# Will this change to a Trainium2 kernel pass its check?

The kernel runs 3 model parts in a row (internvit, dcn, santa) on the 8 cores of one Trainium2 chip. It is written with Tile and Bass and kept as a source tree under src/, which a build step joins into one file. The check builds it, runs it in the instruction-level simulator with the race detector on, and compares the outputs with a reference. The source before the change passes.

## The change

~~~diff
--- a/src/dcn/finish.py
+++ b/src/dcn/finish.py
@@ -49,10 +49,12 @@
         f.finish(t, p.y1, k.c.ident)
         f.finish(z, p.h2all, d.bn, d.bd3, k.stream.slot("d23"))
         keep(k, f, p, s.every1["A"], m)
-def run_rows(k, d, s, i, pair):
-    p = d.parts[i]
-    with k.flows.section("dcn_rows_" + p.name) as f:
-        if i == 1:
-            k.nc.scalar.preload_act_table_set(LOG_EXP)
-        f.finish(rows(k, f, d, p, [pair[:, b, :] for b in range(2)], s.every1[p.name]), pair, k.c.eps5)
+def run_others(k, d, s):
+    pp = k.arena.pp
+    with k.flows.section("dcn_rows") as f:
+        k.nc.scalar.preload_act_table_set(LOG_EXP)
+        c = rows(k, f, d, d.parts[2], [pp[3][:, 0, :]], s.every1["C"])
+        b = rows(k, f, d, d.parts[1], [pp[2][:, i, :] for i in range(2)], s.every1["B"])
+        f.finish(c, pp[3])
+        f.finish(b, pp[2], k.c.eps5)
 
--- a/src/internvit/enter.py
+++ b/src/internvit/enter.py
@@ -10,7 +10,6 @@
         k.stream.issue(f, "d1")
         turn, proj = Turn(k, f, v), Project(k, f, v)
         vbank = [pp[2][:, i, :].rearrange("p (b c) -> p b c", b=4) for i in range(2)]
-        proj.scale_weights()
         turn.block(2)
         turn.block(3)
         proj.lift()
@@ -61,7 +60,6 @@
         f.finish(proj.done[0, 1, 1], v.rsb)
         f.finish(proj.done["v", 1], v.rscol)
         f.finish(proj.const, v.head, v.tail, k.c.rest, k.c.turn)
-        f.finish(proj.scaled, v.gain, v.wraw)
         f.finish(turned, v.cols1, v.cols1b)
         f.finish(att.rowed, v.mneg, v.ws, v.pk1, k.c.ones, k.c.neg)
 
--- a/src/internvit/ln1.py
+++ b/src/internvit/ln1.py
@@ -18,11 +18,11 @@
     k.nc.scalar.preload_act_table_set(LOG_EXP)
     f.finish(k.late.load(f, f.act, k.sems.late), v.pk1)
     quarter(0)
-    k.spid = k.nc.sync.partition_id()
-    xl = f.load(f.sp, k.sems.own[0], v.xl[:], x[bass.ds(k.spid * P, P), :])
     weights = [f.load(f.sp, k.sems.w[b], v.wraw[:, b], ins[cfg.N + "w_" + n].rearrange("(p j) c -> p j c", p=P)) for b, n in enumerate("qkv")]
     for mark in weights:
         f.finish(mark, v.wraw)
+    k.spid = k.nc.sync.partition_id()
+    xl = f.load(f.sp, k.sems.own[0], v.xl[:], x[bass.ds(k.spid * P, P), :])
     for i in range(1, 4):
         quarter(i)
     pairs = x[0:384, :].rearrange("(n t) c -> t n c", t=2)
@@ -34,18 +34,23 @@
     with k.flows.section("vit_padding") as f:
         f.finish(f.dve.tick(k.nc.vector.memset(v.srall[:], 0.0)), v.srall)
         f.finish(f.dve.tick(k.nc.vector.memset(v.lift[:], 0.0)), v.lift)
-def statistics(k, v, between):
+def statistics(k, v, prepare):
     nc, c, pp = k.nc, k.c, k.arena.pp
     with k.flows.section("vit_statistics") as f:
         xl, e, weights = start_loads(k, f, v)
         fixed_parts(k, f, v)
         warm(k, pp[1][:, 0, :], 16)
+        turn = Turn(k, f, v)
+        f.pe.wait(v.loaded[0])
+        turn.block(0)
+        turn.block(1)
+        warm(k, pp[1][:, 0, :], 24)
         m = f.dve.tick(nc.vector.memset(v.bsel[:], 0.0))
         f.dve.wait(m, e)
         nc.vector.tensor_copy(v.gain[:], v.gb[:, 0, :])
-        m = f.dve.tick(nc.vector.tensor_copy(v.bsel[:, :, 3:6], v.gb[:, 1, :].unsqueeze(2).broadcast_to([P, cfg.KB, 3])))
-        f.finish(m, v.bsel, v.gain, v.gb, v.brow)
-        bsel = m
+        bsel = f.dve.tick(nc.vector.tensor_copy(v.bsel[:, :, 3:6], v.gb[:, 1, :].unsqueeze(2).broadcast_to([P, cfg.KB, 3])))
+        f.finish(bsel, v.bsel, v.gain, v.gb, v.brow)
+        prepare(f, bsel, *weights)
         f.dve.wait(statistics_of(k, f, v.st6, v.xl, 2, xl))
         m = aggregate(k, f, [v.mr[:, 0:2]], [v.st6[:]])
         f.act.wait(m)
@@ -58,12 +63,6 @@
         nc.vector.tensor_copy(v.t9[:, :, 2], v.mr[:])
         f.dve.wait(m)
         m = f.dve.tick(nc.vector.tensor_sub(v.t9[:, :, 1], v.mr[:], v.t9[:, :, 0]))
-        turn = Turn(k, f, v)
-        f.pe.wait(v.loaded[0])
-        turn.block(0)
-        turn.block(1)
-        warm(k, pp[1][:, 0, :], 24)
-        between(f, bsel, *weights)
         f.pe.wait(m)
         out = pp[2][0:ROWS, 0, 0:P]
         t = f.pe.tick(nc.tensor.matmul(out, v.t9[:].rearrange("p a b -> p (a b)"), c.ident[:], start=True, stop=True))
--- a/src/internvit/qkv.py
+++ b/src/internvit/qkv.py
@@ -1,16 +1,23 @@
 from src.internvit import config as cfg
 from src.internvit.ln1 import ROWS
 from src.common.pe import accumulate
-from src.common.types import ALU, P
+from src.common.types import ACT, ALU, P
 def lift_rows(k):
     return k.arena.pp[2][0:ROWS, 1, 0:384]
-def bias_rows(k, f, v, *ready):
+def prepare(k, f, v, bsel, *weights):
     nc, c, out = k.nc, k.c, lift_rows(k)
-    f.pe.wait(*ready)
+    f.pe.wait(bsel, *weights)
     for j in range(cfg.KB):
         nc.tensor.matmul(out, v.bsel[:, j, :], v.wraw[:, :, j, :], start=j == 0, stop=False)
     m = f.pe.tick(nc.tensor.matmul(out, c.pos[0:1, :], v.brow[0:1, :, :], start=False, stop=False))
     f.finish(m, v.wraw, v.bsel, v.brow, c.pos, k.arena.pp[2])
+    f.act.wait(bsel, *weights)
+    f.dve.wait(*weights)
+    for j in range(4):
+        a = nc.scalar.activation(v.ws[:, :, j, :], v.wraw[:, :, j, :], ACT.Identity, scale=v.gain[:, j : j + 1])
+        d = nc.vector.tensor_scalar(v.ws[:, :, 4 + j, :], v.wraw[:, :, 4 + j, :], v.gain[:, 4 + j : 5 + j], None, ALU.mult)
+    for m in (f.act.tick(a), f.dve.tick(d)):
+        f.finish(m, v.ws, v.wraw, v.gain)
 class Project:
     def __init__(self, k, f, v):
         self.k, self.f, self.v, self.done = k, f, v, {}
@@ -18,14 +25,8 @@
         self.halves = [rows[:, cfg.HALF * h : cfg.HALF * (h + 1)].rearrange("p (n t) -> p t n", t=2) for h in range(2)]
     def rows(self, half, b):
         return self.halves[half][:, b // 2, P * (b % 2) : P * (b % 2) + P]
-    def scale_weights(self):
-        f, v, nc = self.f, self.v, self.k.nc
-        for j in range(cfg.KB):
-            ins = nc.vector.tensor_scalar(v.ws[:, :, j, :], v.wraw[:, :, j, :], v.gain[:, j : j + 1], None, ALU.mult)
-        self.scaled = f.dve.tick(ins)
     def lift(self):
         f, v, nc, c, out = self.f, self.v, self.k.nc, self.k.c, lift_rows(self.k)
-        f.pe.wait(self.scaled)
         for j in range(cfg.KB):
             ins = nc.tensor.matmul(out, c.neg[:], v.ws[:, :, j, :], start=False, stop=j == cfg.KB - 1)
         m = f.pe.tick(ins)
@@ -48,7 +49,7 @@
     def heads(self, i, half, bank, xt, blocks=range(cfg.KB)):
         f, v, nc = self.f, self.v, self.k.nc
         s = slice(half * cfg.HALF, (half + 1) * cfg.HALF)
-        f.pe.wait(self.scaled, *xt)
+        f.pe.wait(*xt)
         for j in blocks:
             nc.tensor.matmul(bank, v.ws[:, i, j, :], v.xnT[:, j, s], start=j == 0, stop=False)
     def close(self, i, half, bank):
@@ -63,7 +64,7 @@
             self.done[i, half, h] = f.dve.tick(ins)
     def values(self, half, bank, xt, part):
         f, v, nc = self.f, self.v, self.k.nc
-        f.pe.wait(self.scaled, *xt, self.const)
+        f.pe.wait(*xt, self.const)
         for b in (2 * part, 2 * part + 1):
             p = half * 4 + b
             terms = [(v.xnT[:, j, p * P : (p + 1) * P], v.ws[:, 2, j, :]) for j in range(cfg.KB)]
--- a/src/santa/mlp.py
+++ b/src/santa/mlp.py
@@ -23,7 +23,7 @@
         f.pe.wait(c.summed)
         banks = [pp[i // 2][:, i % 2, :].rearrange("p (m q) -> p m q", m=2) for i in range(4)]
         hid = up(k, f, s, norm, banks, statistics, keep)
-        k.stream.issue(f, "sd3", norm.h[2])
+        k.stream.issue(f, "sd3", norm.h[6])
         blocks = s.yall[:].rearrange("p r m t -> p (r m) t")
         for i in range(2):
             m = f.dve.tick(nc.vector.tensor_copy(s.res[:, i : i + 1, :], blocks[:, bass.ds(k.pid + 8 * i, 1), :]))
--- a/src/schedule.py
+++ b/src/schedule.py
@@ -18,7 +18,7 @@
         internvit(k, line, v, m, d, s, att)
         tokens(k, line, m, d, s, dcn(k, line, m, d, s))
 def internvit(k, line, v, m, d, s, att):
-    ln1.statistics(k, v, lambda f, *ready: qkv.bias_rows(k, f, v, *ready))
+    ln1.statistics(k, v, lambda f, *ready: qkv.prepare(k, f, v, *ready))
     line.gather(v.srall[0 : ln1.ROWS], v.sr[0 : ln1.ROWS], "R p c -> S p R c")
     enter.run(k, v, att)
     enter.to_owners(line, v.mixa, v.gotA)
@@ -78,16 +78,15 @@
     vmlp.total_b(k, m)
     smlp.own_rows(k, s, m)
     line.to_first(own_rows(s, m, "B"))
-    finish.run_rows(k, d, s, 1, k.arena.pp[0])
-    line.to_first(rows(s, b))
-    for what in ("1A", "0A", "0B", "1B"):
+    for what in ("1A", "0A", "0B"):
         store(k, s, what)
     smlp.run_down(k, s)
     line.swap(s.got0, s.part0, "R p s t -> s p R t")
     line.swap(s.got1, s.part1, "R p s t -> s p R t")
-    finish.run_rows(k, d, s, 2, k.arena.pp[2])
-    line.to_first(rows(s, c))
-    store(k, s, "1C")
+    finish.run_others(k, d, s)
+    for p in (c, b):
+        line.to_first(rows(s, p))
+        store(k, s, "1" + p.name)
     for i in range(2):
         reduce(k, s, i)
         y2 = ((s.every2a[i], P, s.y2a[i]), (s.every2b[i], 64, s.y2b[i]))
~~~

## Review

The diff moves weight scaling into the statistics section, merges two DCN row sections, moves an own-rows load behind the weights, and changes the stream slot mark for sd3. Which files does src/ hold?

~~~text
$ wc -l src/*
    1 src/NAME
  206 src/build.py
   35 src/common/arena.py
   37 src/common/consts.py
   64 src/common/exchange.py
   49 src/common/flow.py
   17 src/common/kernel.py
   30 src/common/norm.py
   30 src/common/params.py
   18 src/common/pe.py
   29 src/common/stream.py
    9 src/common/types.py
    7 src/dcn/config.py
   75 src/dcn/cross0.py
   87 src/dcn/cross1.py
   57 src/dcn/finish.py
   12 src/dcn/parts.py
   41 src/dcn/plan.py
   16 src/dcn/rows.py
   21 src/dcn/weights.py
  103 src/internvit/attend.py
   17 src/internvit/config.py
   66 src/internvit/enter.py
   31 src/internvit/feed.py
   41 src/internvit/half_b.py
  102 src/internvit/ln1.py
   96 src/internvit/mlp.py
   53 src/internvit/norm2.py
   66 src/internvit/plan.py
   77 src/internvit/qkv.py
   23 src/main.py
   24 src/outputs.py
    8 src/santa/config.py
   35 src/santa/down.py
   46 src/santa/mlp.py
   29 src/santa/plan.py
   52 src/santa/up.py
   96 src/schedule.py
   35 src/setup.py
 1841 total
~~~

The listing shows src/internvit/ln1.py at 102 lines; the diff changes it in three hunks. Which waits and marks order its loads, statistics and the call named between?

~~~text
$ cat -n src/internvit/ln1.py | sed -n '1,80p'
1	import concourse.bass as bass
2	from src.internvit import config as cfg
3	from src.common.norm import aggregate
4	from src.common.norm import statistics as statistics_of
5	from src.common.pe import warm
6	from src.common.types import ACT, LOG_EXP, P
7	ROWS = 9
8	DVE_COPIES = (3, 5)
9	def start_loads(k, f, v):
10	    ins, x, v.loaded = k.ins, k.ins[cfg.N + "x"], []
11	    def quarter(i):
12	        v.loaded.append(f.load(f.sp, k.sems.x[i], v.xs[i][:], x[256 * i : 256 * i + 256, :].rearrange("(p t) c -> p t c", t=2)))
13	        f.finish(v.loaded[i], v.xs[i])
14	    for i, n in enumerate(("g_a", "b_a")):
15	        f.load(f.act, k.sems.early, v.gb[:, i, :], ins[cfg.N + n].rearrange("(p j) -> p j", p=P))
16	    for b, n in enumerate("qkv"):
17	        e = f.load(f.act, k.sems.early, v.brow[0:1, b, :], ins[cfg.N + "b_" + n].rearrange("(o c) -> o c", o=1))
18	    k.nc.scalar.preload_act_table_set(LOG_EXP)
19	    f.finish(k.late.load(f, f.act, k.sems.late), v.pk1)
20	    quarter(0)
21	    k.spid = k.nc.sync.partition_id()
22	    xl = f.load(f.sp, k.sems.own[0], v.xl[:], x[bass.ds(k.spid * P, P), :])
23	    weights = [f.load(f.sp, k.sems.w[b], v.wraw[:, b], ins[cfg.N + "w_" + n].rearrange("(p j) c -> p j c", p=P)) for b, n in enumerate("qkv")]
24	    for mark in weights:
25	        f.finish(mark, v.wraw)
26	    for i in range(1, 4):
27	        quarter(i)
28	    pairs = x[0:384, :].rearrange("(n t) c -> t n c", t=2)
29	    for at, n, rows in ((0, 24, pairs[1]), (24, 24, pairs[0]), (48, 16, x[384:512, :]), (64, 64, x[512:1024, :])):
30	        own = f.load(f.sp, k.sems.own[1], v.xo[at : at + n, :], rows[bass.ds(k.spid * n, n), :])
31	    f.finish(own, v.xo)
32	    return xl, e, weights
33	def padding(k, v):
34	    with k.flows.section("vit_padding") as f:
35	        f.finish(f.dve.tick(k.nc.vector.memset(v.srall[:], 0.0)), v.srall)
36	        f.finish(f.dve.tick(k.nc.vector.memset(v.lift[:], 0.0)), v.lift)
37	def statistics(k, v, between):
38	    nc, c, pp = k.nc, k.c, k.arena.pp
39	    with k.flows.section("vit_statistics") as f:
40	        xl, e, weights = start_loads(k, f, v)
41	        fixed_parts(k, f, v)
42	        warm(k, pp[1][:, 0, :], 16)
43	        m = f.dve.tick(nc.vector.memset(v.bsel[:], 0.0))
44	        f.dve.wait(m, e)
45	        nc.vector.tensor_copy(v.gain[:], v.gb[:, 0, :])
46	        m = f.dve.tick(nc.vector.tensor_copy(v.bsel[:, :, 3:6], v.gb[:, 1, :].unsqueeze(2).broadcast_to([P, cfg.KB, 3])))
47	        f.finish(m, v.bsel, v.gain, v.gb, v.brow)
48	        bsel = m
49	        f.dve.wait(statistics_of(k, f, v.st6, v.xl, 2, xl))
50	        m = aggregate(k, f, [v.mr[:, 0:2]], [v.st6[:]])
51	        f.act.wait(m)
52	        m = f.act.tick(nc.scalar.activation(v.lnv[:], v.mr[:, 1:2], ACT.Ln, bias=c.eps6[:]))
53	        f.act.wait(m)
54	        nc.scalar.activation(v.mr[:, 1:2], v.lnv[:], ACT.Exp, scale=0.5)
55	        m = f.act.tick(nc.scalar.activation(v.mr[:, 2:3], v.lnv[:], ACT.Exp, scale=-0.5))
56	        f.dve.wait(m)
57	        m = f.dve.tick(nc.vector.tensor_copy(v.t9[:, :, 0], v.mr[:]))
58	        nc.vector.tensor_copy(v.t9[:, :, 2], v.mr[:])
59	        f.dve.wait(m)
60	        m = f.dve.tick(nc.vector.tensor_sub(v.t9[:, :, 1], v.mr[:], v.t9[:, :, 0]))
61	        turn = Turn(k, f, v)
62	        f.pe.wait(v.loaded[0])
63	        turn.block(0)
64	        turn.block(1)
65	        warm(k, pp[1][:, 0, :], 24)
66	        between(f, bsel, *weights)
67	        f.pe.wait(m)
68	        out = pp[2][0:ROWS, 0, 0:P]
69	        t = f.pe.tick(nc.tensor.matmul(out, v.t9[:].rearrange("p a b -> p (a b)"), c.ident[:], start=True, stop=True))
70	        f.dve.wait(t)
71	        m = f.dve.tick(nc.vector.tensor_copy(v.sr[0:ROWS, :], out))
72	        f.finish(m, v.sr, v.mr, v.t9, v.lnv, v.xl, v.st6, c.eps6, pp[2])
73	        f.finish(t, c.ident, c.ones, pp[1])
74	        for b, pair in ((0, pp[0]), (1, pp[3])):
75	            f.finish(turn.out[b], v.xnT, pair)
76	def fixed_parts(k, f, v):
77	    parts = ((v.va[:, 0, :, 64:128], 1.0, ()), (v.va[:, 1, :, 0:64], 1.0, (v.va,)), (v.mneg[:], 0.0, (v.mneg,)))
78	    parts += ((v.ka[64:128, :, :], 0.0, ()), (v.qa[64:128, :, :], 0.0, (v.qa,)), (v.ka[64:65, :, :], 1.0, (v.ka,)))
79	    for part, value, tensors in parts:
80	        m = f.pool.tick(k.nc.gpsimd.memset(part, value))
~~~

The listing shows src/internvit/qkv.py at 77 lines. Which readers of v.ws and which uses of the mark scaled does it hold?

~~~text
$ cat -n src/internvit/qkv.py | sed -n '1,77p'
1	from src.internvit import config as cfg
2	from src.internvit.ln1 import ROWS
3	from src.common.pe import accumulate
4	from src.common.types import ALU, P
5	def lift_rows(k):
6	    return k.arena.pp[2][0:ROWS, 1, 0:384]
7	def bias_rows(k, f, v, *ready):
8	    nc, c, out = k.nc, k.c, lift_rows(k)
9	    f.pe.wait(*ready)
10	    for j in range(cfg.KB):
11	        nc.tensor.matmul(out, v.bsel[:, j, :], v.wraw[:, :, j, :], start=j == 0, stop=False)
12	    m = f.pe.tick(nc.tensor.matmul(out, c.pos[0:1, :], v.brow[0:1, :, :], start=False, stop=False))
13	    f.finish(m, v.wraw, v.bsel, v.brow, c.pos, k.arena.pp[2])
14	class Project:
15	    def __init__(self, k, f, v):
16	        self.k, self.f, self.v, self.done = k, f, v, {}
17	        rows = v.srall[:].rearrange("p r c -> p (r c)")
18	        self.halves = [rows[:, cfg.HALF * h : cfg.HALF * (h + 1)].rearrange("p (n t) -> p t n", t=2) for h in range(2)]
19	    def rows(self, half, b):
20	        return self.halves[half][:, b // 2, P * (b % 2) : P * (b % 2) + P]
21	    def scale_weights(self):
22	        f, v, nc = self.f, self.v, self.k.nc
23	        for j in range(cfg.KB):
24	            ins = nc.vector.tensor_scalar(v.ws[:, :, j, :], v.wraw[:, :, j, :], v.gain[:, j : j + 1], None, ALU.mult)
25	        self.scaled = f.dve.tick(ins)
26	    def lift(self):
27	        f, v, nc, c, out = self.f, self.v, self.k.nc, self.k.c, lift_rows(self.k)
28	        f.pe.wait(self.scaled)
29	        for j in range(cfg.KB):
30	            ins = nc.tensor.matmul(out, c.neg[:], v.ws[:, :, j, :], start=False, stop=j == cfg.KB - 1)
31	        m = f.pe.tick(ins)
32	        f.dve.wait(m)
33	        nc.vector.tensor_copy(v.head[0:ROWS, :], out)
34	        m = f.dve.tick(nc.vector.tensor_scalar(v.tail[0:ROWS, :], out, c.rest[0:ROWS, :], None, ALU.mult))
35	        f.dve.wait(m)
36	        self.const = f.dve.tick(nc.vector.scalar_tensor_tensor(v.lift[0:ROWS, :], v.head[0:ROWS, :], c.turn[0:ROWS, :], v.tail[0:ROWS, :], ALU.mult, ALU.add))
37	    def inverses(self, banks, columns):
38	        f, v, nc, c = self.f, self.v, self.k.nc, self.k.c
39	        for half in range(2):
40	            m = f.pe.tick(nc.tensor.matmul(banks[half], c.invs[:], self.halves[half], start=True, stop=True))
41	            f.act.wait(m)
42	            self.spreadable = f.act.tick(nc.scalar.copy(v.rsb[:, half, :], banks[half]))
43	        for b in range(8):
44	            ins = nc.tensor.matmul(columns[:, b : b + 1], self.rows(b // 4, b % 4), c.inv[:], start=True, stop=True)
45	        m = f.pe.tick(ins)
46	        f.dve.wait(m)
47	        self.columns = f.dve.tick(nc.vector.tensor_copy(v.rscol[:], columns[:, 0:8]))
48	    def heads(self, i, half, bank, xt, blocks=range(cfg.KB)):
49	        f, v, nc = self.f, self.v, self.k.nc
50	        s = slice(half * cfg.HALF, (half + 1) * cfg.HALF)
51	        f.pe.wait(self.scaled, *xt)
52	        for j in blocks:
53	            nc.tensor.matmul(bank, v.ws[:, i, j, :], v.xnT[:, j, s], start=j == 0, stop=False)
54	    def close(self, i, half, bank):
55	        f, v, nc = self.f, self.v, self.k.nc
56	        s = slice(half * cfg.HALF, (half + 1) * cfg.HALF)
57	        f.pe.wait(self.const)
58	        m = f.pe.tick(nc.tensor.matmul(bank, v.lift[:, P * i : P * (i + 1)], self.halves[half], start=False, stop=True))
59	        f.dve.wait(m, self.spreadable)
60	        for h in range(cfg.HEADS):
61	            a = slice(64 * h, 64 * h + 64)
62	            ins = nc.vector.scalar_tensor_tensor((v.qa, v.ka)[i][0:64, h, s], bank[a, :], (cfg.SCALE, 1.0)[i], v.rsb[a, half, :], ALU.mult, ALU.mult)
63	            self.done[i, half, h] = f.dve.tick(ins)
64	    def values(self, half, bank, xt, part):
65	        f, v, nc = self.f, self.v, self.k.nc
66	        f.pe.wait(self.scaled, *xt, self.const)
67	        for b in (2 * part, 2 * part + 1):
68	            p = half * 4 + b
69	            terms = [(v.xnT[:, j, p * P : (p + 1) * P], v.ws[:, 2, j, :]) for j in range(cfg.KB)]
70	            ins = accumulate(self.k, bank[:, b, :], terms + [(self.rows(half, b), v.lift[:, 2 * P :])])
71	        m = f.pe.tick(ins)
72	        if part:
73	            f.dve.wait(m, self.columns)
74	            for h in range(cfg.HEADS):
75	                c = slice(64 * h, 64 * h + 64)
76	                ins = nc.vector.tensor_mul(v.va[:, h, 4 * half : 4 * half + 4, c], bank[:, :, c], v.rscol[:, 4 * half : 4 * half + 4].unsqueeze(2).broadcast_to([P, 4, 64]))
77	            self.done["v", half] = f.dve.tick(ins)
~~~

The listing shows src/internvit/enter.py at 66 lines. What does it wait on before reading v.ws, and what does it finish at its end?

~~~text
$ cat -n src/internvit/enter.py | sed -n '1,66p'
1	from src.internvit.ln1 import Turn
2	from src.internvit.qkv import Project
3	from src.common.pe import warm
4	from src.common.types import BF16
5	def to_owners(line, mix, got):
6	    line.swap(got, mix[:].rearrange("p (s q) -> p s q", s=8), "R p s q -> s p R q")
7	def run(k, v, att):
8	    pp = k.arena.pp
9	    with k.flows.section("vit_attention") as f:
10	        k.stream.issue(f, "d1")
11	        turn, proj = Turn(k, f, v), Project(k, f, v)
12	        vbank = [pp[2][:, i, :].rearrange("p (b c) -> p b c", b=4) for i in range(2)]
13	        proj.scale_weights()
14	        turn.block(2)
15	        turn.block(3)
16	        proj.lift()
17	        turn.block(4)
18	        turn.block(5)
19	        xa = [turn.out[i] for i in range(2, 4)]
20	        kbank, qbank = pp[1][:, 0, :], pp[1][:, 1, :]
21	        proj.heads(1, 0, kbank, xa)
22	        turn.block(6)
23	        turn.block(7)
24	        xb = [turn.out[i] for i in range(4, 8)]
25	        proj.inverses([pp[2][:, i, :] for i in range(2)], qbank)
26	        proj.close(1, 0, kbank)
27	        f.pe.wait(proj.columns)
28	        proj.heads(0, 0, qbank, xa)
29	        proj.close(0, 0, qbank)
30	        f.pe.wait(proj.done[1, 0, 1])
31	        proj.heads(1, 1, kbank, xb)
32	        proj.close(1, 1, kbank)
33	        turned = k.late.turn(f, turn.out[7], pp[3][:, 1, :].bitcast(BF16))
34	        f.pe.wait(proj.spreadable)
35	        proj.values(0, vbank[0], xa, 0)
36	        att.max_unit(f, 0, 0, [proj.done[1, 0, 0], proj.done[0, 0, 0], proj.done[1, 1, 0], turn.out[6]])
37	        proj.values(0, vbank[0], xa, 1)
38	        att.max_unit(f, 0, 1, [turned])
39	        proj.values(1, vbank[1], xb, 0)
40	        proj.values(1, vbank[1], xb, 1)
41	        att.max_unit(f, 0, 2)
42	        att.max_unit(f, 0, 3)
43	        f.pe.wait(proj.done[0, 0, 1])
44	        proj.heads(0, 1, qbank, xb, range(4))
45	        f.pe.wait(proj.done["v", 1], proj.done["v", 0])
46	        warm(k, pp[2][:, 1, :], 4)
47	        att.max_row(f, 0)
48	        proj.heads(0, 1, qbank, xb, range(4, 8))
49	        proj.close(0, 1, qbank)
50	        projected = att.projected(f)
51	        att.mixfree = [proj.done[1, 1, 1], proj.done[0, 1, 1]]
52	        att.stage(f, 0, True)
53	        att.stage(f, 1, True, v.mixa)
54	        att.stage(f, 2, True, v.mixa)
55	        last = att.read[att.blocks - 1]
56	        f.finish(att.mixfree[1], v.mixa, v.rc)
57	        f.finish(att.exps[att.blocks - 1], pp[2])
58	        f.finish(att.row[3], v.qa, pp[0], pp[3])
59	        f.finish(last, pp[1], v.qa, v.ka, v.va, v.pT, k.c.ident)
60	        f.finish(projected, v.xnT, v.srall, v.lift, k.c.invs, k.c.inv)
61	        f.finish(proj.done[0, 1, 1], v.rsb)
62	        f.finish(proj.done["v", 1], v.rscol)
63	        f.finish(proj.const, v.head, v.tail, k.c.rest, k.c.turn)
64	        f.finish(proj.scaled, v.gain, v.wraw)
65	        f.finish(turned, v.cols1, v.cols1b)
66	        f.finish(att.rowed, v.mneg, v.ws, v.pk1, k.c.ones, k.c.neg)
~~~

The listing shows src/common/flow.py at 49 lines, which likely defines section, wait, tick and finish. How do these carry order within and between sections?

~~~text
$ cat -n src/common/flow.py | sed -n '1,49p'
1	from contextlib import contextmanager
2	ENGINES = ("pe", "act", "dve", "pool", "sp")
3	SETS = 3
4	class Lane:
5	    def __init__(self, eng, sem, section):
6	        self.eng, self.sem, self.section, self.n, self.seen = eng, sem, section, 0, {}
7	    def tick(self, ins):
8	        ins.then_inc(self.sem, 1)
9	        self.n += 1
10	        return (self.sem, self.n, self.section)
11	    def wait(self, *marks):
12	        for mark in marks:
13	            if mark is not None and mark[2] == self.section and self.seen.get(id(mark[0]), 0) < mark[1]:
14	                self.seen[id(mark[0])] = mark[1]
15	                self.eng.wait_ge(mark[0], mark[1])
16	class Flow:
17	    def __init__(self, done, lanes, section):
18	        self.done, self.lanes, self.section, self.loads = done, lanes, section, {}
19	        for name, lane in lanes.items():
20	            setattr(self, name, lane)
21	    def load(self, lane, sem, out, in_):
22	        lane.eng.dma_start(out=out, in_=in_).then_inc(sem, 16)
23	        self.loads[sem] = self.loads.get(sem, 0) + 16
24	        return (sem, self.loads[sem], self.section)
25	    def finish(self, mark, *tensors):
26	        self.done.setdefault(mark[:2], []).extend(t[:] for t in tensors)
27	    def end(self, *tensors, lanes=ENGINES):
28	        for name in lanes:
29	            if self.lanes[name].n:
30	                self.finish((self.lanes[name].sem, self.lanes[name].n), *tensors)
31	class Flows:
32	    def __init__(self, tc):
33	        nc = tc.nc
34	        self.tc, self.count = tc, 0
35	        self.engines = dict(pe=nc.tensor, act=nc.scalar, dve=nc.vector, pool=nc.gpsimd, sp=nc.sync)
36	        self.sems = [{e: tc.alloc_semaphore(f"{e}{i}") for e in ENGINES} for i in range(SETS)]
37	    @contextmanager
38	    def section(self, name):
39	        sems = self.sems[self.count % SETS]
40	        self.count += 1
41	        done = {}
42	        flow = Flow(done, {e: Lane(self.engines[e], sems[e], self.count) for e in ENGINES}, self.count)
43	        with self.tc.tile_critical(name=name, done=done):
44	            yield flow
45	            for lane in flow.lanes.values():
46	                if lane.n:
47	                    done.setdefault((lane.sem, lane.n), [])
48	            for sem, n in flow.loads.items():
49	                done.setdefault((sem, n), [])
~~~

Named hazards: DVE reads v.gain in prepare after waiting for weights but not bsel; ws read in vit_attention without scaled; pp[2], pp[3] in the merged rows section. How do the pages treat one engine reading its own earlier write?

~~~text
$ grep -rnE '[Ss]ame[- ]engine|own (earlier )?(write|output)|in.order|pipelin' docs
(library or docs, not printed)
~~~

The first part of src/internvit/ln1.py ended at line 80. What does Turn wait on, and which engine copies its blocks?

~~~text
$ cat -n src/internvit/ln1.py | sed -n '76,102p'
76	def fixed_parts(k, f, v):
77	    parts = ((v.va[:, 0, :, 64:128], 1.0, ()), (v.va[:, 1, :, 0:64], 1.0, (v.va,)), (v.mneg[:], 0.0, (v.mneg,)))
78	    parts += ((v.ka[64:128, :, :], 0.0, ()), (v.qa[64:128, :, :], 0.0, (v.qa,)), (v.ka[64:65, :, :], 1.0, (v.ka,)))
79	    for part, value, tensors in parts:
80	        m = f.pool.tick(k.nc.gpsimd.memset(part, value))
81	        f.pool.wait(m)
82	        f.finish(m, *tensors)
83	class Turn:
84	    def __init__(self, k, f, v):
85	        self.k, self.f, self.v = k, f, v
86	        self.banks = [k.arena.pp[i][:].rearrange("p b (k q) -> p (b k) q", k=4) for i in (0, 3)]
87	        self.turned, self.out = {}, {}
88	    def block(self, b):
89	        f, v, nc, k = self.f, self.v, self.k.nc, self.k
90	        i, t = b // 2, b % 2
91	        at = cfg.HALF * (i // 2) + 256 * t + P * (i % 2)
92	        bank = self.banks[b % 2]
93	        x = v.xs[i][:, t, :].rearrange("p (f j) -> p j f", j=cfg.KB)
94	        f.pe.wait(self.out.get(b - 2))
95	        for j in range(cfg.KB):
96	            ins = nc.tensor.matmul(bank[:, j, :], x[:, j, :], k.c.ident[:], start=True, stop=True)
97	        self.turned[b] = f.pe.tick(ins)
98	        lane, copy = (f.dve, nc.vector.tensor_copy) if b in DVE_COPIES else (f.act, nc.scalar.copy)
99	        lane.wait(self.turned[b])
100	        self.out[b] = lane.tick(copy(v.xnT[:, :, at : at + P], bank))
101	        if t:
102	            f.finish(self.turned[b], v.xs[i])
~~~

The merged function run_others calls rows and finish for parts B and C. What do run_a, keep and the old run_rows in src/dcn/finish.py do with banks and marks?

~~~text
$ cat -n src/dcn/finish.py | sed -n '1,57p'
1	from src.common.norm import aggregate, inverse_root
2	from src.common.pe import accumulate, blocks, turn
3	from src.common.types import ALU, BF16, LOG_EXP, P
4	def normalize(k, f, d, p):
5	    nc, r = k.nc, slice(0, p.rows)
6	    xp, mv, rs = p.xp[r], p.mv[r], p.rs[r]
7	    m = aggregate(k, f, [mv[:, b, :] for b in range(p.blocks)], [p.stall[r, :, b, :] for b in range(p.blocks)])
8	    root = inverse_root(k, f, rs, mv[:, :, 1], k.c.eps5[r], m)
9	    f.dve.wait(m)
10	    for b in range(p.blocks):
11	        ins = nc.vector.scalar_tensor_tensor(xp[:, b, :], xp[:, b, :], mv[:, b, 0:1], d.gn[r], ALU.subtract, ALU.mult)
12	    return f.dve.tick(ins), root
13	def deep(k, f, d, p, b, bank, ready, *free):
14	    w3, out, r = k.stream.view("d23", 1), bank[0 : p.rows, 0:256], slice(0, p.rows)
15	    f.pe.wait(*free)
16	    biases = [(k.c.ident[:, r], t[:]) for t in (d.bn, d.bd3)]
17	    z = f.pe.tick(accumulate(k, out, biases + [(p.h2all[:, j, p.block(b)], w3[:, j, :]) for j in range(8)]))
18	    f.dve.wait(z, *ready)
19	    return f.dve.tick(k.nc.vector.scalar_tensor_tensor(p.y1[r, b, :], p.xp[r, b, :], p.rs[r, b : b + 1], out, ALU.mult, ALU.add)), z
20	def keep(k, f, p, every, made):
21	    f.dve.wait(made)
22	    m = f.dve.tick(k.nc.vector.tensor_copy(every[0 : p.rows, 0], p.y1[0 : p.rows]))
23	    f.finish(m, every, p.y1)
24	def rows(k, f, d, p, banks, every):
25	    ready = normalize(k, f, d, p)
26	    for b in range(p.blocks):
27	        m, z = deep(k, f, d, p, b, banks[b], ready)
28	    f.finish(m, p.xp, p.stall, p.mv, p.rs, d.gn, p.y1)
29	    f.finish(z, p.h2all, d.bn, d.bd3, k.c.ident, k.stream.slot("d23"))
30	    keep(k, f, p, every, m)
31	    return m
32	def run_a(k, d, s):
33	    nc, pp, p = k.nc, k.arena.pp, d.parts[0]
34	    with k.flows.section("dcn_tokens") as f:
35	        bank = [pp[0][:, i, 0:P].bitcast(BF16).rearrange("p (m q) -> p m q", m=2) for i in range(2)]
36	        ready = normalize(k, f, d, p)
37	        made = [deep(k, f, d, p, b, pp[2][:, b, :], ready) for b in range(2)]
38	        for b, (m, z) in enumerate(made):
39	            f.pe.wait(m)
40	            t = f.pe.tick(turn(k, [bank[b][:, i, 0:96] for i in range(2)], blocks(p.y1[0:96, b, :], 2)))
41	            f.dve.wait(m)
42	            sm = f.dve.tick(nc.vector.bn_stats(d.st3[0:96, b, :], p.y1[0:96, b, :]))
43	            f.act.wait(t)
44	            ym = f.act.tick(nc.scalar.copy(d.y1T[:, :, p.block(b)], bank[b][:, :, 0:96]))
45	        f.finish(sm, d.st3)
46	        f.finish(ym, d.y1T, pp[0])
47	        f.finish(m, pp[2], p.xp, p.stall, p.mv, p.rs, d.gn, k.c.eps5)
48	        f.finish(sm, p.y1)
49	        f.finish(t, p.y1, k.c.ident)
50	        f.finish(z, p.h2all, d.bn, d.bd3, k.stream.slot("d23"))
51	        keep(k, f, p, s.every1["A"], m)
52	def run_rows(k, d, s, i, pair):
53	    p = d.parts[i]
54	    with k.flows.section("dcn_rows_" + p.name) as f:
55	        if i == 1:
56	            k.nc.scalar.preload_act_table_set(LOG_EXP)
57	        f.finish(rows(k, f, d, p, [pair[:, b, :] for b in range(2)], s.every1[p.name]), pair, k.c.eps5)
~~~

Lines 43 to 48 of ln1.py write v.gain on DVE with no wait after it. Turn.block 0 and 1 wait on loaded[0] and copy on ACT. Line 325 of 02-vector-engine.md speaks of a same-engine read after a write. What does that page say decides such a hazard?

~~~text
$ cat -n docs/trainium-docs/engines/02-vector-engine.md | sed -n '310,345p'
(library or docs, not printed)
~~~

run_others puts C and B results into y1. Which offsets does src/dcn/plan.py give them?

~~~text
$ cat -n src/dcn/plan.py | sed -n '1,41p'
1	from src.common.types import BF16, F32
2	PER = {"A": 24, "B": 24, "C": 16}
3	def parts(name, shape, dtype, *at):
4	    return {name + p: (shape(per, per // 16 + per // 24), dtype, a) for (p, per), a in zip(PER.items(), at, strict=True)}
5	PLACES = {
6	    **parts("yT", lambda n, b: [8, 8, n], BF16, 0, 3072, 6144),
7	    **parts("own", lambda n, b: [2, 8 * n], BF16, 55296, 56064, 56832),
8	    **parts("x1", lambda n, b: [2, 8 * n], F32, 57344, 63488, 62464),
9	    **parts("x1h", lambda n, b: [2, 8 * n], BF16, 65536, 66304, 67072),
10	    **parts("h1", lambda n, b: [2, 8 * n], BF16, 67584, 68352, 44544),
11	    "flag": ([1], F32, 69120),
12	    "gn": ([256], BF16, 69632),
13	    "bn": ([256], BF16, 70144),
14	    "bd3": ([256], BF16, 70656),
15	    "pk2": ([128], BF16, 72192),
16	    "cols2": ([47], F32, 72448),
17	    "flags": ([8, 1], F32, 76256),
18	    **parts("stall", lambda n, b: [8, b, 6], F32, 76512, 76896, 73152),
19	    "st3": ([2, 6], F32, 77280),
20	    **parts("st", lambda n, b: [b, 6], F32, 77376, 77440, 77344),
21	    **parts("mv", lambda n, b: [b, 2], F32, 77504, 77536, 77632),
22	    **parts("rs", lambda n, b: [b], F32, 77568, 77600, 77792),
23	    "bc0": ([2], F32, 77728),
24	    **parts("h2all", lambda n, b: [8, 8 * n], BF16, 79872, 82944, 86016),
25	}
26	OVER_UP = {
27	    **parts("x1all", lambda n, b: [8, 2, 8 * n], BF16, 0, 6144, 12288),
28	    **parts("d2got", lambda n, b: [8, 8 * n], BF16, 16384, 19456, 22528),
29	    **parts("d2p", lambda n, b: [8, 8 * n], BF16, 24576, 27648, 30720),
30	}
31	OVER_C0 = {
32	    **parts("x2", lambda n, b: [2, 8 * n], F32, 0, 1536, 3072),
33	    "xpA": ([2, 256], F32, 4096),
34	    "xpB": ([2, 256], F32, 6144),
35	}
36	LATER = {
37	    **parts("y1", lambda n, b: [b, 256], BF16, 40960, 41984, 43008),
38	    **parts("h2", lambda n, b: [8 * n], BF16, 43520, 43904, 44288),
39	    "xpC": ([1, 256], F32, 63488),
40	    "y1T": ([2, 192], BF16, 49152),
41	}
~~~

The vector engine page reports stale reads measured on trn2, in the default relaxed ordering mode, between two consecutive DVE ops with no semaphore; a semaphore or one DVE op in between removed them. The bsel copy lies between the gain copy and the scaling. What does the rest of the section say?

~~~text
$ cat -n docs/trainium-docs/engines/02-vector-engine.md | sed -n '345,400p'
(library or docs, not printed)
~~~

The vector page calls a same-engine read after write unsafe without a semaphore, though one intervening operation removes the stale read on the chip. Prepare lacks the bsel wait on DVE. Does the check report the v.gain read as a race?

## Verdict

1. The change moves the scaling of v.wraw into v.ws from vit_attention to prepare in vit_statistics, on ACT and DVE, and merges the B and C rows.
2. v.gain is copied on DVE at line 45 of src/internvit/ln1.py. Before, its reader lay in vit_attention, a later section, behind the finish of v.gain at line 47. Now the reader is in the same section. ACT and PE wait for bsel, but DVE waits for the weight loads alone. Those loads are issued by SP and wait for no DVE mark. The DVE reads of v.gain are thus ordered by no semaphore.
3. The vector page says the drain after a DVE op does not make such a read safe, and that raw Bass has to write the semaphore itself. It also reports that one intervening DVE op removed the stale reads measured on trn2; here the bsel copy lies in between. The source waits at lines 53 and 59 of ln1.py before an engine reads what it wrote itself. The detector's own rule was not read; likely it reports a data race.
4. v.ws readers in vit_attention lose scaled, but finish names v.ws for both ACT and DVE marks; likely closed.
5. PE runs both turn blocks before prepare, as before, so no cycle of waits was seen there.
6. run_others uses pp[3] and pp[2], each finished by a DVE mark. xpB, xpC, y1B and y1C have separate offsets in src/dcn/plan.py.

Forecast: data race.

## The check

~~~text
tile_stack_internvit_dcn_santa.py: 37 modules, 1672 lines
E   concourse.bass_interp.WorkerRaceCondition: Worker process crashed during simulation: 1 (exit code 1), 2 (exit code 1), 3 (exit code 1), 4 (exit code 1), 5 (exit code 1), 6 (exit code 1), 7 (exit code 1), 8 (exit code 1)
E   Worker 1 raised bass_rust.RaceCondition: Single-core race (core 0)
E   READ(timed_kernel/vit_gain_179) without proper synchronization with prior op WRITE(timed_kernel/vit_gain_179) which is DVE instruction #16, but this READ is only synchronized with DVE instructions through #15.
E   Prior Instruction I-414 : DVE TensorCopy wait:S[early]>=80 out=[dt.float32@timed_kernel/vit_gain_179_set:[[8, 128], [1, 8]]] in=[dt.bfloat16@timed_kernel/vit_gb_180_set:[[16, 128], [1, 8]]]  layer=timed_kernel
E   Current Instruction I-437 : DVE TensorScalarPtr wait:S[w2]>=16 out=[dt.bfloat16@timed_kernel/vit_ws_159_set+512:[[3072, 128], [1024, 3], [1, 128]]] in=[dt.bfloat16@timed_kernel/vit_wraw_158_set+512:[[3072, 128], [1024, 3], [1, 128]], dt.float32@timed_kernel/vit_gain_179_set+4:[[8, 128], [1, 1]]] op0=AluOpType.mult reverse0=False op1=AluOpType.bypass reverse1=False apply_transpose=False is_tensor_scalar_addr=False is_scalar_tensor_tensor=False is_tensor_tensor_scan=False negate_second_output=False  layer=timed_kernel
E   Prior WRITE AP: PhysicalAccessPattern(ap=[[8, 128], [1, 8]], offset=0, dtype=dt.float32, dynamic_ap_info=None, memref='timed_kernel/vit_gain_179', memsetref='timed_kernel/vit_gain_179_set', shape_register=None, bass_ap=None)
E   Current READ AP: PhysicalAccessPattern(ap=[[8, 128], [1, 1]], offset=4, dtype=dt.float32, dynamic_ap_info=None, memref='timed_kernel/vit_gain_179', memsetref='timed_kernel/vit_gain_179_set', shape_register=None, bass_ap=None)
E   Shadow view of prior WRITE:48
E   Shadow view of current READ:52
E   Prior Instruction Traceback:
E     File "test_sim_stack_internvit_dcn_santa.py", line 1161, in test_tile_stack_internvit_dcn_santa
E       _rtest()
E     File "test_sim_stack_internvit_dcn_santa.py", line 867, in test_tile_stack_internvit_dcn_santa
E       _ret = tile_stack_internvit_dcn_santa_kernel(tc, ins, outs)
E     File "src/main.py:23, in tile_stack_internvit_dcn_santa_kernel
E       schedule__run(k)
E     File "src/schedule.py:18, in schedule__run
E       schedule__internvit(k, line, v, m, d, s, att)
E     File "src/schedule.py:21, in schedule__internvit
E       internvit_ln1__statistics(k, v, lambda f, *ready: internvit_qkv__prepare(k, f, v, *ready))
E     File "src/internvit/ln1.py:50, in internvit_ln1__statistics
E       nc.vector.tensor_copy(v.gain[:], v.gb[:, 0, :])
E   Current Instruction Traceback:
E     File "test_sim_stack_internvit_dcn_santa.py", line 1161, in test_tile_stack_internvit_dcn_santa
E       _rtest()
E     File "test_sim_stack_internvit_dcn_santa.py", line 867, in test_tile_stack_internvit_dcn_santa
E       _ret = tile_stack_internvit_dcn_santa_kernel(tc, ins, outs)
E     File "src/main.py:23, in tile_stack_internvit_dcn_santa_kernel
E       schedule__run(k)
E     File "src/schedule.py:18, in schedule__run
E       schedule__internvit(k, line, v, m, d, s, att)
E     File "src/schedule.py:21, in schedule__internvit
E       internvit_ln1__statistics(k, v, lambda f, *ready: internvit_qkv__prepare(k, f, v, *ready))
E     File "src/internvit/ln1.py:53, in internvit_ln1__statistics
E       prepare(f, bsel, *weights)
E     File "src/schedule.py:21, in <lambda>
E       internvit_ln1__statistics(k, v, lambda f, *ready: internvit_qkv__prepare(k, f, v, *ready))
E     File "src/internvit/qkv.py:18, in internvit_qkv__prepare
E       d = nc.vector.tensor_scalar(v.ws[:, :, 4 + j, :], v.wraw[:, :, 4 + j, :], v.gain[:, 4 + j : 5 + j], None, common_types__ALU.mult)
E   caused by RuntimeError: in instruction I-437: OpDebugInfo(OpDebugInfoData { op_name: None, tensorizer_id: None, filename: Some("tile_stack_internvit_dcn_santa.py"), lineno: Some(1285), bass_funcname: Some("internvit_qkv__prepare"), kernel_name: Some("test_tile_stack_internvit_dcn_santa:timed_kernel"), 
E   (The other workers' errors are in this exception's `raised`, and on stderr.)
1 failed
~~~

## Finding the cause

The detector reports the v.gain read in prepare as a race with the copy at line 50 of ln1.py. Does adding bsel to the DVE wait in prepare cure that race and leave another fault visible?

The message names a DVE TensorScalarPtr, I-437, that reads v.gain at line 18 of src/internvit/qkv.py, and the DVE TensorCopy I-414 that wrote it at line 50 of src/internvit/ln1.py, DVE instruction #16. The read is synchronized with DVE instructions through #15 only. Both are in one section on one engine. The bsel mark is ticked by the DVE copy that follows the gain copy, so waiting for it would cover #16, and ACT waits for it. The change gave DVE f.dve.wait(*weights) alone, and the weight loads do not depend on the gain copy. The scaling loop moved into prepare by the change therefore set off the race.

~~~diff
--- a/src/internvit/qkv.py
+++ b/src/internvit/qkv.py
@@ -12,7 +12,7 @@
     m = f.pe.tick(nc.tensor.matmul(out, c.pos[0:1, :], v.brow[0:1, :, :], start=False, stop=False))
     f.finish(m, v.wraw, v.bsel, v.brow, c.pos, k.arena.pp[2])
     f.act.wait(bsel, *weights)
-    f.dve.wait(*weights)
+    f.dve.wait(bsel, *weights)
     for j in range(4):
         a = nc.scalar.activation(v.ws[:, :, j, :], v.wraw[:, :, j, :], ACT.Identity, scale=v.gain[:, j : j + 1])
         d = nc.vector.tensor_scalar(v.ws[:, :, 4 + j, :], v.wraw[:, :, 4 + j, :], v.gain[:, 4 + j : 5 + j], None, ALU.mult)
~~~

The race on v.gain should vanish, because the DVE then waits for the tick of the copy behind the gain write. The kernel likely passes; the slot of sd3 and the delayed B rows were not fully traced and remain the places where another fault could show.

~~~text
tile_stack_internvit_dcn_santa.py: 37 modules, 1672 lines
Relative error of output 0 in the simulator: 2.665e-03
Relative error of output 1 in the simulator: 4.486e-03
Relative error of output 2 in the simulator: 5.110e-03
1 passed
~~~

## Why

The change moved the reads of v.gain from vit_attention into prepare, which runs in vit_statistics, where DVE writes v.gain. There DVE waited for the weight loads alone. The first run ended in a RaceCondition: the DVE read at line 18 of src/internvit/qkv.py was synchronized with DVE instructions through #15, but #16, the copy at line 50 of src/internvit/ln1.py, wrote v.gain. The mark bsel is ticked on the DVE copy behind that write. Adding bsel to the DVE wait was the sole edit, and the check then passed. To carry away: the DVE read of v.gain failed in the section of its DVE write with no wait covering that write; it held there with the wait on bsel, and before the change in a later section, with v.gain finished under that mark.

Read before the verdict: src/internvit/ln1.py:1-80, src/internvit/qkv.py:1-77, src/internvit/enter.py:1-66, src/common/flow.py:1-49, src/internvit/ln1.py:76-102, src/dcn/finish.py:1-57, docs/trainium-docs/engines/02-vector-engine.md:310-345, src/dcn/plan.py:1-41, docs/trainium-docs/engines/02-vector-engine.md:345-400.
